# Will this change to a Trainium2 kernel pass its check?

The kernel runs 3 model parts in a row (loftr, citri, dsdec) on the 8 cores of one Trainium2 chip. It is written with Tile and Bass and kept as a source tree under src/, which a build step joins into one file. The check builds it, runs it in the instruction-level simulator with the race detector on, and compares the outputs with a reference. The source before the change passes.

## The change

~~~diff
--- a/src/citri/config.py
+++ b/src/citri/config.py
@@ -4,4 +4,5 @@
 CONV_N = 139
 NEXT = slice(117, 128, 2)
 VEC = dict(taps=0, g_a=88, b_a=96, b_up=104, b_down=112, b_sq=120, b_ex=121, ls=129)
+ORDER = (0, 4, 1, 5, 2, 6, 3, 7)
 
--- a/src/citri/conv.py
+++ b/src/citri/conv.py
@@ -1,4 +1,4 @@
-from src.citri.config import CONV_N, FIRST, OWN_IN, OWN_OUT, TAPS
+from src.citri.config import CONV_N, FIRST, ORDER, OWN_IN, OWN_OUT, TAPS
 from src.common.ops import OP, spread
 from src.common.gemm import product
 BANKS = (0, 1, 7)
@@ -10,24 +10,26 @@
     return n._replace(pool=n.pool + len(blocks))
 def edges(k, n):
     nc, a = k.nc, k.a
-    for engine, sem, first, m, e in ((nc.vector, k.dve, 128, 5, 2), (nc.gpsimd, k.pool, 122, 6, 3)):
-        engine.wait_ge(k.act, n.act)
-        engine.wait_ge(k.dve, n.dve)
-        engine.tensor_scalar(a.y0c[:, :, first:first + m], a.y0c[:, :, first:first + m], a.edge[:, e:e + 1], None, OP.mult).then_inc(sem, 1)
+    early, late = (128, 5, 2), (122, 6, 3)
+    for engine, sem, h, (first, m, e) in ((nc.gpsimd, k.pool, 0, early), (nc.gpsimd, k.pool, 0, late), (nc.vector, k.dve, 1, early), (nc.gpsimd, k.pool, 1, late)):
+        cols = a.y0c[:, 2 * h:2 * h + 2, first:first + m]
+        engine.wait_ge(k.act, n.act - 1 + h)
+        engine.wait_ge(k.dve, n.dve - 1 + h)
+        engine.tensor_scalar(cols, cols, a.edge[:, e:e + 1], None, OP.mult).then_inc(sem, 1)
     at = 0
     for first, m in (*OWN_IN, (150, 32)):
         nc.gpsimd.tensor_copy(a.y0o[:, :, at:at + m], a.y0c[:, :, first:first + m]).then_inc(k.pool, 1)
         at += m
-    return n._replace(dve=n.dve + 1, pool=n.pool + 4)
-def run(k, n):
+    ready = (((k.pool, n.pool + 2),), ((k.pool, n.pool + 3), (k.dve, n.dve + 1)))
+    return n._replace(dve=n.dve + 1, pool=n.pool + 6), ready
+def run(k, n, ready):
     nc, a = k.nc, k.a
-    nc.tensor.wait_ge(k.act, n.act)
-    nc.tensor.wait_ge(k.dve, n.dve)
-    nc.tensor.wait_ge(k.pool, n.pool - 3)
-    for b in range(8):
-        out = a.f32(BANKS[b // 3])[:, (b % 3) * CONV_N:(b % 3 + 1) * CONV_N]
+    for s, b in enumerate(ORDER):
+        for sem, value in ready[s // 4] if s % 4 == 0 else ():
+            nc.tensor.wait_ge(sem, value)
+        out = a.f32(BANKS[s // 3])[:, (s % 3) * CONV_N:(s % 3 + 1) * CONV_N]
         ins = product(k, out, ((a.diag[:, b, j, :], a.y0c[:, b % 4, FIRST + j:FIRST + j + CONV_N]) for j in range(TAPS)))
-        if b in (2, 5, 7):
+        if s in (2, 5, 7):
             ins.then_inc(k.pe, 1)
     return n._replace(pe=n.pe + 3)
 def parts(a, i):
--- a/src/citri/norm.py
+++ b/src/citri/norm.py
@@ -1,5 +1,5 @@
 from src.citri import conv
-from src.citri.config import VEC
+from src.citri.config import ORDER, VEC
 from src.common import consts, norms
 def run(k, n, pe):
     nc, a = k.nc, k.a
@@ -18,9 +18,10 @@
                      [(a.c2[:, s, :], a.c2q[:, s, :], 2 * i + 2) for i, s in enumerate(spans)])
     n = norms.deviation(k, n, a.ones10[:], 3, 128, [(a.c2q[:, b, :], n.act - 2 + b // 3) for b in range(8)], a.eps[:, 1:2], a.rs3[:])
     consts.warm(k, 6, 18)
-    return norms.scale(k, n, a.c2, a.rs3[:], a.h3, 128, a.vc2[:, VEC["g_a"]:VEC["g_a"] + 8])
+    return norms.scale(k, n, a.c2, a.rs3[:], a.h3, 128, a.vc2, [VEC["g_a"] + b for b in ORDER])
 def bias(k, n):
     k.nc.vector.wait_ge(k.act, n.act)
-    k.nc.vector.tensor_copy(k.a.h3[:, :, 128:129], k.a.vc2[:, VEC["b_a"]:VEC["b_a"] + 8].unsqueeze(2)).then_inc(k.dve, 1)
+    bias = k.a.vc2[:, VEC["b_a"]:VEC["b_a"] + 8].rearrange("p (h q) -> p q h", h=2)
+    k.nc.vector.tensor_copy(k.a.h3[:, :, 128].rearrange("p (q h) -> p q h", h=2), bias).then_inc(k.dve, 1)
     return n._replace(dve=n.dve + 1)
 
--- a/src/citri/up.py
+++ b/src/citri/up.py
@@ -1,4 +1,4 @@
-from src.citri.config import VEC
+from src.citri.config import ORDER, VEC
 from src.citri.pair import HALF
 from src.citri.plan import WUP
 from src.common import stream
@@ -13,8 +13,8 @@
         out = a.f32(o % 4)
         if o >= 4 or not own:
             nc.tensor.wait_ge(k.act, n.act + o - 3)
-        ready = [[(k.dve, n.dve - 7 + i), stream.landed(k, WUP + i // 4)] if own and o == 0 else [] for i in range(8)]
-        product(k, out[:, 0:width], ((block(a.wup, i, o), x[:, i, 0:width], *ready[i]) for i in range(8))).then_inc(k.pe, 1)
+        ready = [[(k.dve, n.dve - 7 + i), stream.landed(k, WUP + b // 4)] if own and o == 0 else [] for i, b in enumerate(ORDER)]
+        product(k, out[:, 0:width], ((block(a.wup, b, o), x[:, i, 0:width], *ready[i]) for i, b in enumerate(ORDER))).then_inc(k.pe, 1)
         if own:
             at = VEC["b_up"] + o
             nc.vector.wait_ge(k.pe, n.pe + o + 1)
--- a/src/common/norms.py
+++ b/src/common/norms.py
@@ -25,11 +25,10 @@
     nc.scalar.wait_ge(k.act, n.act + 1)
     nc.scalar.activation(out=rstd, in_=rstd, func=AF.Exp, scale=-0.5).then_inc(k.act, 1)
     return n._replace(pe=n.pe + 1, act=n.act + 2)
-def scale(k, n, c, rstd, out, width, gain):
+def scale(k, n, c, rstd, out, width, vectors, gains):
     nc = k.nc
     nc.vector.wait_ge(k.act, n.act)
-    blocks = c.shape[1]
-    for b in range(blocks):
-        nc.vector.scalar_tensor_tensor(out[:, b, 0:width], c[:, b, :], gain[:, b:b + 1], rstd, OP.mult, OP.mult).then_inc(k.dve, 1)
-    return n._replace(dve=n.dve + blocks)
+    for b, g in enumerate(gains):
+        nc.vector.scalar_tensor_tensor(out[:, b, 0:width], c[:, b, :], vectors[:, g:g + 1], rstd, OP.mult, OP.mult).then_inc(k.dve, 1)
+    return n._replace(dve=n.dve + len(gains))
 
--- a/src/loftr/mlp.py
+++ b/src/loftr/mlp.py
@@ -20,7 +20,7 @@
                      [(a.c1[:, 2 * h:2 * h + 2, :], a.c1q[:, 2 * h:2 * h + 2, :], h + 1) for h in range(2)])
     n = norms.deviation(k, n, a.ones5[:], 0, NP, [(a.c1q[:, b, :], n.act - 1 + b // 2) for b in range(4)], a.eps[:, 0:1], a.rs2[:])
     consts.warm(k, 1, 16)
-    return norms.scale(k, n, a.c1, a.rs2[:], a.h2, NP, a.vc1[:, VEC["g_m"]:VEC["g_m"] + 4])
+    return norms.scale(k, n, a.c1, a.rs2[:], a.h2, NP, a.vc1, [VEC["g_m"] + b for b in range(4)])
 def bias(k, n):
     k.nc.vector.wait_ge(k.act, n.act)
     k.nc.vector.tensor_copy(k.a.h2[:, :, NP:NP + 1], k.a.vc1[:, VEC["b_m"]:VEC["b_m"] + 4].unsqueeze(2)).then_inc(k.dve, 1)
@@ -49,14 +49,13 @@
         ins = product(k, out, ((block(a.wmdown, i, o), a.hid1[:, i, :], *[(k.act, n.act - 7 + i)] * (o == 0)) for i in range(8)), start=False, shared=True)
         if o % 2:
             ins.then_inc(k.pe, 1)
-    nc.vector.wait_ge(k.pe, n.pe + 1)
-    nc.scalar.wait_ge(k.pe, n.pe + 2)
     for o in range(4):
         src = a.f32(5 + o // 2)[:, (o % 2) * NP:(o % 2) * NP + NP]
         bias = a.vc1[:, VEC["b_mdown"] + o:VEC["b_mdown"] + o + 1]
-        if o < 2:
+        (nc.scalar if o % 2 else nc.vector).wait_ge(k.pe, n.pe + o // 2 + 1)
+        if o % 2:
+            nc.scalar.activation(out=a.y0c[:, o, :], in_=src, func=AF.Identity, bias=bias).then_inc(k.act, 1)
+        else:
             nc.vector.tensor_scalar(a.y0c[:, o, :], src, bias, None, OP.add).then_inc(k.dve, 1)
-        else:
-            nc.scalar.activation(out=a.y0c[:, o, :], in_=src, func=AF.Identity, bias=bias).then_inc(k.act, 1)
     return n._replace(pe=n.pe + 2, act=n.act + 2, dve=n.dve + 2)
 
--- a/src/schedule.py
+++ b/src/schedule.py
@@ -54,9 +54,9 @@
         n = mlp.down(k, n)
         stream.run(k, plan1.WMUP, load.weights(k, "w_mup", "w_mdown"))
         stream.run(k, plan2.WUP, load2.second(k, o.pe))
-        n = conv.edges(k, n)
+        n, ready = conv.edges(k, n)
         load3.latent(k)
-        n = c = conv.run(k, n)
+        n = c = conv.run(k, n, ready)
         n = r = out.turn(k, n)
         n = vectors.blank(k, n)
         n = norm2.run(k, n, c.pe)
~~~

## Review

The change reorders the eight blocks of the convolution, splits each edge mask by block pair and deals the y0c evacuation to vector and scalar by the parity of o. What does src/citri/conv.py do before the change in edges, run and parts?

~~~text
$ cat -n src/citri/conv.py | sed -n '1,39p'
1	from src.citri.config import CONV_N, FIRST, OWN_IN, OWN_OUT, TAPS
2	from src.common.ops import OP, spread
3	from src.common.gemm import product
4	BANKS = (0, 1, 7)
5	def diagonals(k, n, blocks):
6	    for b in blocks:
7	        taps = k.a.vc2[:, 0:88].rearrange("p (j b) -> p j b", b=8)[:, :, b]
8	        k.nc.gpsimd.affine_select(out=k.a.diag[:, b], in_=spread(taps, 2, 128), compare_op=OP.is_equal, fill=0.0, base=0,
9	                                  pattern=[[0, TAPS], [-1, 128]], channel_multiplier=1).then_inc(k.pool, 1)
10	    return n._replace(pool=n.pool + len(blocks))
11	def edges(k, n):
12	    nc, a = k.nc, k.a
13	    for engine, sem, first, m, e in ((nc.vector, k.dve, 128, 5, 2), (nc.gpsimd, k.pool, 122, 6, 3)):
14	        engine.wait_ge(k.act, n.act)
15	        engine.wait_ge(k.dve, n.dve)
16	        engine.tensor_scalar(a.y0c[:, :, first:first + m], a.y0c[:, :, first:first + m], a.edge[:, e:e + 1], None, OP.mult).then_inc(sem, 1)
17	    at = 0
18	    for first, m in (*OWN_IN, (150, 32)):
19	        nc.gpsimd.tensor_copy(a.y0o[:, :, at:at + m], a.y0c[:, :, first:first + m]).then_inc(k.pool, 1)
20	        at += m
21	    return n._replace(dve=n.dve + 1, pool=n.pool + 4)
22	def run(k, n):
23	    nc, a = k.nc, k.a
24	    nc.tensor.wait_ge(k.act, n.act)
25	    nc.tensor.wait_ge(k.dve, n.dve)
26	    nc.tensor.wait_ge(k.pool, n.pool - 3)
27	    for b in range(8):
28	        out = a.f32(BANKS[b // 3])[:, (b % 3) * CONV_N:(b % 3 + 1) * CONV_N]
29	        ins = product(k, out, ((a.diag[:, b, j, :], a.y0c[:, b % 4, FIRST + j:FIRST + j + CONV_N]) for j in range(TAPS)))
30	        if b in (2, 5, 7):
31	            ins.then_inc(k.pe, 1)
32	    return n._replace(pe=n.pe + 3)
33	def parts(a, i):
34	    out, at, m = [], 0, (3, 3, 2)[i]
35	    bank = a.f32(BANKS[i])[:, 0:m * CONV_N].rearrange("p (b c) -> p b c", b=m)
36	    for first, n in OWN_OUT:
37	        out.append((bank[:, :, first:first + n], slice(3 * i, 3 * i + m), slice(at, at + n), m))
38	        at += n
39	    return out
~~~

In which order do mlp.down, conv.edges, conv.run, norm and up run in src/schedule.py, and what stands between them?

~~~text
$ cat -n src/schedule.py | sed -n '1,80p'
1	from src.citri import conv, down, gate, pair, up
2	from src.citri import load as load2
3	from src.citri import norm as norm2
4	from src.citri import out as out2
5	from src.citri import plan as plan2
6	from src.common import consts, rows, stream
7	from src.common.kernel import START
8	from src.common.sections import close, section, solo
9	from src.dsdec import cache, context, final, latent, scores, vectors, weights
10	from src.dsdec import down as down3
11	from src.dsdec import load as load3
12	from src.dsdec import mlp as mlp3
13	from src.dsdec import oproj as oproj3
14	from src.dsdec import plan as plan3
15	from src.dsdec import query as query3
16	from src.loftr import kv, load, mlp, norm, oproj, out, query, state
17	from src.loftr import plan as plan1
18	def first(k):
19	    with section(k, "state", "01234567", plan1.STATE, ("state", 4, k.a.ssend[:])):
20	        load.start(k)
21	        n = consts.fixed(k, START)
22	        k.nc.tensor.wait_ge(k.dve, 1)
23	        consts.warm(k, 3, 60)
24	        n, ready = norm.run(k, n)
25	        n = p = kv.project(k, n, ready)
26	        consts.warm(k, 5, 12)
27	        n = kv.counts(k, n)
28	        n = kv.activate(k, n, p.pe)
29	        n = kv.state(k, n, k.mark.state)
30	        n = query.project(k, n)
31	        n = load2.taps(k, n)
32	        n = load2.columns(k, n)
33	        n = load.columns(k, n)
34	        n = consts.means(k, n)
35	        n = state.blank(k, n)
36	        consts.warm(k, 3, 24)
37	        close(k, n, "state")
38	    return n
39	def second(k, n):
40	    a = k.a
41	    with section(k, "dense", "01234567", plan1.DENSE + plan2.DENSE,
42	                 ("h3", 1, a.h3[:]), ("y0r", 1, a.y0r[:])):
43	        stream.behind(k, 1)
44	        n = vectors.columns(k, n)
45	        n = mlp.bias(k, n)
46	        n = norm2.bias(k, n)
47	        n = conv.diagonals(k, n, range(8))
48	        n = state.total(k, n)
49	        n = query.mix(k, n)
50	        n = o = oproj.run(k, n)
51	        n = mlp.norm(k, n)
52	        n = mlp.up(k, n)
53	        n = vectors.turn(k, n)
54	        n = mlp.down(k, n)
55	        stream.run(k, plan1.WMUP, load.weights(k, "w_mup", "w_mdown"))
56	        stream.run(k, plan2.WUP, load2.second(k, o.pe))
57	        n = conv.edges(k, n)
58	        load3.latent(k)
59	        n = c = conv.run(k, n)
60	        n = r = out.turn(k, n)
61	        n = vectors.blank(k, n)
62	        n = norm2.run(k, n, c.pe)
63	        k.nc.vector.wait_ge(k.dve, n.dve)
64	        k.nc.vector.nop().then_inc(k.mark.h3, 1)
65	        n = up.run(k, n, True)
66	        n = out.copy(k, n, r.pe)
67	        k.nc.vector.wait_ge(k.dve, n.dve)
68	        k.nc.vector.nop().then_inc(k.mark.y0r, 1)
69	        stream.run(k, plan3.WQ, load3.second(k))
70	        close(k, n, "dense")
71	    k.tc.no_sync_barrier()
72	    return n
73	def half(k, n):
74	    a = k.a
75	    pair.norm(k)
76	    with solo(k, "rows0", k.y0[:, :], a.y0r[:]):
77	        rows.send(k, out.places(k, k.y0), k.far.y0, k.sent.y0)
78	        k.nc.gpsimd.nop().then_inc(k.mark.rows0, 1)
79	    k.tc.no_sync_barrier()
80	    with section(k, "pair", "01234567", plan2.PAIR):
~~~

src/schedule.py lines 54 to 67 show conv.edges directly after mlp.down and two streams, then load3.latent, conv.run and out.turn, and conv.py lines 24 to 26 show the waits that leave with the change. What do src/loftr/mlp.py lines 1 to 61 show of the increments on act, dve and pe and of the banks used by norm, up and down?

~~~text
$ cat -n src/loftr/mlp.py | sed -n '1,61p'
1	from src.common import consts, norms, stream
2	from src.common.ops import AF, OP
3	from src.loftr.config import NP, VEC
4	from src.loftr.plan import WMDOWN, WMUP
5	from src.common.gemm import block, product
6	def norm(k, n):
7	    nc, a = k.nc, k.a
8	    half = [a.f32(5 + h)[:, 0:2 * NP].rearrange("p (b c) -> p b c", b=2) for h in range(2)]
9	    nc.vector.wait_ge(k.pe, n.pe - 1)
10	    nc.vector.tensor_copy(a.x1b[:, 0:2, :], half[0]).then_inc(k.dve, 1)
11	    nc.scalar.wait_ge(k.pe, n.pe)
12	    nc.scalar.copy(a.x1b[:, 2:4, :], half[1]).then_inc(k.act, 1)
13	    n = n._replace(act=n.act + 1, dve=n.dve + 1)
14	    consts.warm(k, 1, 6)
15	    nc.tensor.wait_ge(k.act, n.act)
16	    nc.tensor.wait_ge(k.dve, n.dve)
17	    n = norms.mean(k, n, a.ones5[:], 7, NP, [a.x1b[:, b, :] for b in range(4)], a.mu1[:])
18	    consts.warm(k, 1, 16)
19	    n = norms.center(k, n, [(half[h], a.c1[:, 2 * h:2 * h + 2, :], a.mu1[:], 2) for h in range(2)],
20	                     [(a.c1[:, 2 * h:2 * h + 2, :], a.c1q[:, 2 * h:2 * h + 2, :], h + 1) for h in range(2)])
21	    n = norms.deviation(k, n, a.ones5[:], 0, NP, [(a.c1q[:, b, :], n.act - 1 + b // 2) for b in range(4)], a.eps[:, 0:1], a.rs2[:])
22	    consts.warm(k, 1, 16)
23	    return norms.scale(k, n, a.c1, a.rs2[:], a.h2, NP, a.vc1[:, VEC["g_m"]:VEC["g_m"] + 4])
24	def bias(k, n):
25	    k.nc.vector.wait_ge(k.act, n.act)
26	    k.nc.vector.tensor_copy(k.a.h2[:, :, NP:NP + 1], k.a.vc1[:, VEC["b_m"]:VEC["b_m"] + 4].unsqueeze(2)).then_inc(k.dve, 1)
27	    return n._replace(dve=n.dve + 1)
28	def up(k, n):
29	    nc, a = k.nc, k.a
30	    stream.wait(nc.tensor, k, WMUP)
31	    for o in range(8):
32	        out = a.f32(1 + o % 4)
33	        if o >= 4:
34	            nc.tensor.wait_ge(k.act, n.act + o - 3)
35	        product(k, out[:, 0:NP + 1], ((block(a.wmup, i, o), a.h2[:, i, :], *[(k.dve, n.dve - 3 + i)] * (o == 0)) for i in range(4))).then_inc(k.pe, 1)
36	        at = VEC["b_mup"] + o
37	        nc.vector.wait_ge(k.pe, n.pe + o + 1)
38	        nc.vector.tensor_tensor(a.gb1[:, o:o + 1], out[:, NP:NP + 1], a.vc1[:, at:at + 1], OP.add).then_inc(k.dve, 1)
39	        nc.scalar.wait_ge(k.dve, n.dve + o + 1)
40	        nc.scalar.activation(out=a.hid1[:, o, :], in_=out[:, 0:NP], func=AF.Gelu_apprx_tanh, bias=a.gb1[:, o:o + 1]).then_inc(k.act, 1)
41	    return n._replace(pe=n.pe + 8, act=n.act + 8, dve=n.dve + 8)
42	def down(k, n):
43	    nc, a = k.nc, k.a
44	    stream.wait(nc.tensor, k, WMDOWN)
45	    nc.scalar.preload_act_table_set("natural_log_exp_and_others")
46	    for o in range(4):
47	        at = (o % 2) * NP
48	        out = a.f32(5 + o // 2)[:, at:at + NP]
49	        ins = product(k, out, ((block(a.wmdown, i, o), a.hid1[:, i, :], *[(k.act, n.act - 7 + i)] * (o == 0)) for i in range(8)), start=False, shared=True)
50	        if o % 2:
51	            ins.then_inc(k.pe, 1)
52	    nc.vector.wait_ge(k.pe, n.pe + 1)
53	    nc.scalar.wait_ge(k.pe, n.pe + 2)
54	    for o in range(4):
55	        src = a.f32(5 + o // 2)[:, (o % 2) * NP:(o % 2) * NP + NP]
56	        bias = a.vc1[:, VEC["b_mdown"] + o:VEC["b_mdown"] + o + 1]
57	        if o < 2:
58	            nc.vector.tensor_scalar(a.y0c[:, o, :], src, bias, None, OP.add).then_inc(k.dve, 1)
59	        else:
60	            nc.scalar.activation(out=a.y0c[:, o, :], in_=src, func=AF.Identity, bias=bias).then_inc(k.act, 1)
61	    return n._replace(pe=n.pe + 2, act=n.act + 2, dve=n.dve + 2)
~~~

mlp.py lines 44 to 48 put the down banks at 5 and 6. Which column ranges do FIRST, OWN_IN and OWN_OUT hold?

~~~text
$ cat -n src/citri/config.py | sed -n '1,6p'
1	TAPS = 11
2	OWN_IN, OWN_OUT = ((6, 116), (133, 12)), ((0, 116), (127, 12))
3	FIRST = 1
4	CONV_N = 139
5	NEXT = slice(117, 128, 2)
6	VEC = dict(taps=0, g_a=88, b_a=96, b_up=104, b_down=112, b_sq=120, b_ex=121, ls=129)
~~~

config.py line 2 gives OWN_IN columns 6 to 121 and 133 to 144, so the y0o copies leave out the masked columns 122 to 132. What do src/citri/norm.py lines 1 to 25 assume about the order of blocks in the banks, in c2 and in ub?

~~~text
$ cat -n src/citri/norm.py | sed -n '1,25p'
1	from src.citri import conv
2	from src.citri.config import VEC
3	from src.common import consts, norms
4	def run(k, n, pe):
5	    nc, a = k.nc, k.a
6	    for i, (engine, copy, sem) in enumerate(((nc.scalar, nc.scalar.copy, k.act), (nc.vector, nc.vector.tensor_copy, k.dve), (nc.scalar, nc.scalar.copy, k.act))):
7	        engine.wait_ge(k.pe, pe - 2 + i)
8	        for src, b, c, m in conv.parts(a, i):
9	            copy(a.ub[:, b, c], src).then_inc(sem, 1)
10	    n = n._replace(act=n.act + 4, dve=n.dve + 2)
11	    consts.warm(k, 2, 8)
12	    nc.tensor.wait_ge(k.act, n.act)
13	    nc.tensor.wait_ge(k.dve, n.dve)
14	    n = norms.mean(k, n, a.ones10[:], 2, 128, [a.ub[:, b, :] for b in range(8)], a.mu2[:])
15	    consts.warm(k, 6, 24)
16	    spans = (slice(0, 3), slice(3, 6), slice(6, 8))
17	    n = norms.center(k, n, [(src, a.c2[:, b, c], a.mu2[:, c], m) for i in range(3) for src, b, c, m in conv.parts(a, i)],
18	                     [(a.c2[:, s, :], a.c2q[:, s, :], 2 * i + 2) for i, s in enumerate(spans)])
19	    n = norms.deviation(k, n, a.ones10[:], 3, 128, [(a.c2q[:, b, :], n.act - 2 + b // 3) for b in range(8)], a.eps[:, 1:2], a.rs3[:])
20	    consts.warm(k, 6, 18)
21	    return norms.scale(k, n, a.c2, a.rs3[:], a.h3, 128, a.vc2[:, VEC["g_a"]:VEC["g_a"] + 8])
22	def bias(k, n):
23	    k.nc.vector.wait_ge(k.act, n.act)
24	    k.nc.vector.tensor_copy(k.a.h3[:, :, 128:129], k.a.vc2[:, VEC["b_a"]:VEC["b_a"] + 8].unsqueeze(2)).then_inc(k.dve, 1)
25	    return n._replace(dve=n.dve + 1)
~~~

What do src/citri/up.py lines 1 to 25 wait on for each block and which product order do they use?

~~~text
$ cat -n src/citri/up.py | sed -n '1,25p'
1	from src.citri.config import VEC
2	from src.citri.pair import HALF
3	from src.citri.plan import WUP
4	from src.common import stream
5	from src.common.gemm import block, product
6	from src.common.ops import AF, OP
7	def run(k, n, own):
8	    nc, a = k.nc, k.a
9	    x, hid, width = (a.h3, a.hid2, 129) if own else (a.h3p, a.hidp, 128)
10	    if not own:
11	        nc.tensor.wait_ge(k.pair.h3, HALF)
12	    for o in range(8):
13	        out = a.f32(o % 4)
14	        if o >= 4 or not own:
15	            nc.tensor.wait_ge(k.act, n.act + o - 3)
16	        ready = [[(k.dve, n.dve - 7 + i), stream.landed(k, WUP + i // 4)] if own and o == 0 else [] for i in range(8)]
17	        product(k, out[:, 0:width], ((block(a.wup, i, o), x[:, i, 0:width], *ready[i]) for i in range(8))).then_inc(k.pe, 1)
18	        if own:
19	            at = VEC["b_up"] + o
20	            nc.vector.wait_ge(k.pe, n.pe + o + 1)
21	            nc.vector.tensor_tensor(a.gb2[:, o:o + 1], out[:, 128:129], a.vc2[:, at:at + 1], OP.add).then_inc(k.dve, 1)
22	            nc.scalar.wait_ge(k.dve, n.dve + o + 1)
23	        nc.scalar.wait_ge(k.pe, n.pe + o + 1)
24	        nc.scalar.activation(out=hid[:, o, :], in_=out[:, 0:128], func=AF.Gelu_apprx_tanh, bias=a.gb2[:, o:o + 1]).then_inc(k.act, 1)
25	    return n._replace(pe=n.pe + 8, act=n.act + 8, dve=n.dve + (8 if own else 0))
~~~

norm.py and up.py showed per-slot use. schedule.py line 60 calls out.turn of src/loftr after conv.run. What do src/loftr/out.py lines 1 to 15 wait on before PE reads y0o, and which banks are written?

~~~text
$ cat -n src/loftr/out.py | sed -n '1,15p'
1	from src.common import transposes
2	def turn(k, n):
3	    nc, a = k.nc, k.a
4	    nc.tensor.wait_ge(k.pool, n.pool)
5	    for t, m in ((0, 128), (1, 32)):
6	        transposes.turn(k, 4 + t, ((a.y0o[:, b, t * 128:t * 128 + m], b * 128) for b in range(4))).then_inc(k.pe, 1)
7	    return n._replace(pe=n.pe + 2)
8	def copy(k, n, pe):
9	    for t, m in ((0, 128), (1, 32)):
10	        k.nc.vector.wait_ge(k.pe, pe - 1 + t)
11	        k.nc.vector.tensor_copy(k.a.y0r[:m, t, :], k.a.bf(4 + t)[:m, 0:512]).then_inc(k.dve, 1)
12	    return n._replace(dve=n.dve + 2)
13	def places(k, every):
14	    return [[(every[96 + 116 * r:212 + 116 * r, :], k.a.y0r[0:116, 0, :]), (every[12 * r:12 * r + 12, :], k.a.y0r[116:128, 0, :]),
15	               (every[1024 + 32 * r:1056 + 32 * r, :], k.a.y0r[0:32, 1, :])] for r in range(8)]
~~~

out.py line 4 waits for the full pool count before PE reads y0o. In mlp.down, after the change vector and scalar both read bank 5, and mlp.py lines 49 to 60 with the change give both engines only the PE count as a wait. Which files of lib/concourse hold the race detector?

~~~text
$ grep -rnE '[Rr]ace.?[Dd]etect|SemaphoreRace|semaphore race|race condition|data race' lib/concourse
(library or docs, not printed)
~~~

The grep pointed to lib/concourse/race_detector.pyi. What do its first lines say on races?

~~~text
$ cat -n lib/concourse/race_detector.pyi | sed -n '1,75p'
(library or docs, not printed)
~~~

race_detector.pyi lines 44 to 49 name a conflict of two unordered engines in one PSUM bank within one quadrant of 32 partitions, reads included. Which docs/ lines speak of PSUM access by two engines?

~~~text
$ grep -rnE 'PSUM (bank|read).*(engine|concurren|simultan|fault|fatal)|(same|one) PSUM bank|semaphore race|SemaphoreRace|[Rr]ace detector|RaceCondition' docs/trainium-docs
(library or docs, not printed)
~~~

The docs grep pointed to docs/trainium-docs/memories/02-psum.md lines 11, 189 and 206. Does that rule also cover two reads of different bytes, as vector and scalar would make in bank 5?

~~~text
$ cat -n docs/trainium-docs/memories/02-psum.md | sed -n '180,215p'
(library or docs, not printed)
~~~

The hazard is that vector and scalar read bank 5 for o 0 and 1, and bank 6 for o 2 and 3, unordered. 02-psum.md line 206 says that the detector reports accesses of two engines to one bank and quadrant that nothing orders, whichever bytes they touch. Does src/common/sections.py make a critical section?

~~~text
$ cat -n src/common/sections.py | sed -n '1,10p'
1	CLOSERS = 4
2	def section(k, name, banks, names, *ready):
3	    done = {(getattr(k.fin, name), CLOSERS): k.a.pick(names, banks)} | {(getattr(k.mark, m), value): [tensor] for m, value, tensor in ready}
4	    return k.tc.tile_critical(name=name, done=done)
5	def solo(k, mark, *tensors):
6	    return k.tc.tile_critical(name=mark, done={(getattr(k.mark, mark), 1): list(tensors)})
7	def close(k, n, name):
8	    for engine, sem, count in ((k.nc.tensor, k.pe, n.pe), (k.nc.scalar, k.act, n.act), (k.nc.vector, k.dve, n.dve), (k.nc.gpsimd, k.pool, n.pool)):
9	        engine.wait_ge(sem, count)
10	        engine.nop().then_inc(getattr(k.fin, name), 1)
~~~

sections.py lines 2 to 6 show that the dense section is a tc.tile_critical body, likely with no bank ordering added. Does the run report vector and scalar in bank 5 or bank 6 without an order between them?

## Verdict

1. The change permutes the convolution blocks, splits the edge masks by block pair, and moves the y0c evacuation in mlp.down to vector for even o and scalar for odd o.
2. Order: ORDER gives b % 4 = 0,0,1,1 and then 2,2,3,3. The first mask pair on gpsimd waits for act n.act - 1 and dve n.dve - 1, so PE has blocks 0 and 1 at pool n.pool + 2; blocks 2 and 3 wait for pool n.pool + 3 and dve n.dve + 1. Three masks plus three copies give pool + 6, which out.py line 4 awaits.
3. y0o: config.py line 2 and the copy of columns 150 to 181 leave out the masked columns 122 to 132.
4. Values: gains, the bias column and wup rows follow ORDER.
5. PSUM: mlp.py line 55 places o 0 and 1 in bank 5 and o 2 and 3 in bank 6. Before, vector alone read bank 5 and scalar alone bank 6. Now both engines read each bank after the same PE count, and neither waits for the other.
6. race_detector.pyi lines 44 to 49 and 02-psum.md line 206 make that a PsumBankConflict, reads included, whatever the bytes. sections.py line 4 opens a tile_critical body, and none of the lines read adds an order. This weighs most: data race, likely in bank 5.

Forecast: data race.

## The check

~~~text
tile_stack_loftr_citri_dsdec.py: 49 modules, 1550 lines
E   concourse.bass_interp.WorkerRaceCondition: Worker process crashed during simulation: 1 (exit code 1), 2 (exit code 1), 3 (exit code 1), 4 (exit code 1), 5 (exit code 1), 6 (exit code 1), 7 (exit code 1), 8 (exit code 1)
E   Worker 1 raised bass_rust.PsumBankConflict: PSUM bank conflict (core 0): Activation READ(bank5) and the earlier DVE READ(bank5) both use PSUM bank 5, partitions 0-31, and nothing orders them: the earlier instruction is DVE instruction #57 and engine Activation is only synchronized with DVE instructions through #53. Two engines may not access one 2048-byte PSUM bank within the same 32-partition quadrant at the same time, reads included and whether or not their bytes overlap (here partitions 0-127 on DVE and 0-127 on Activation): the bank is one single-ported RAM per partition and the hardware does not arbitrate. On trn2 the NEFF runs to completion and NRT reports TRAINIUM_NC_ERROR_TYPE_PSUM_COLLISION (NRT_EXEC_COMPLETED_WITH_ERR, code 1004), a colliding read can return corrupted data and a colliding Activation or DVE write is mostly dropped; measured for every pairing of a PE write, an Activation read or write and a DVE read or write in one block, clean across quadrants and across banks. Order the two with a semaphore wait, or put them on different banks. (neuron-cc's scheduler fe
E   Prior Instruction I-908 : DVE TensorScalarPtr wait:S[at_pe]>=33 out=[dt.bfloat16@timed_kernel/y0c_168_set:[[728, 128], [1, 182]]] in=[dt.float32@bank5_set:[[512, 128], [1, 182]], dt.float32@timed_kernel/vc1_104_set+24:[[28, 128], [1, 1]]] op0=AluOpType.add reverse0=False op1=AluOpType.bypass reverse1=False apply_transpose=False is_tensor_scalar_addr=False is_scalar_tensor_tensor=False is_tensor_tensor_scan=False negate_second_output=False  update:S[at_dve]++1 layer=timed_kernel
E   Current Instruction I-910 : ACT Activation wait:S[at_pe]>=33 out=[dt.bfloat16@timed_kernel/y0c_168_set+182:[[728, 128], [1, 182]]] in=[dt.float32@bank5_set+182:[[512, 128], [1, 182]], dt.float32@timed_kernel/vc1_104_set+25:[[28, 128], [1, 1]], 1, 0] func=ActivationFunctionType.Identity  update:S[at_act]++1 layer=timed_kernel
E   Prior READ AP: PhysicalAccessPattern(ap=[[512, 128], [1, 182]], offset=0, dtype=dt.float32, dynamic_ap_info=None, memref='bank5', memsetref='bank5_set', shape_register=None, bass_ap=None)
E   Current READ AP: PhysicalAccessPattern(ap=[[512, 128], [1, 182]], offset=182, dtype=dt.float32, dynamic_ap_info=None, memref='bank5', memsetref='bank5_set', shape_register=None, bass_ap=None)
E   Prior Instruction Traceback:
E     File "test_sim_stack_loftr_citri_dsdec.py", line 1161, in test_tile_stack_loftr_citri_dsdec
E       _rtest()
E     File "test_sim_stack_loftr_citri_dsdec.py", line 867, in test_tile_stack_loftr_citri_dsdec
E       _ret = tile_stack_loftr_citri_dsdec_kernel(tc, ins, outs)
E     File "src/main.py:9, in tile_stack_loftr_citri_dsdec_kernel
E       schedule__run(common_kernel__Kernel(tc, ins, outs))
E     File "src/schedule.py:154, in schedule__run
E       n = schedule__second(k, n)
E     File "src/schedule.py:54, in schedule__second
E       n = loftr_mlp__down(k, n)
E     File "src/loftr/mlp.py:59, in loftr_mlp__down
E       nc.vector.tensor_scalar(a.y0c[:, o, :], src, bias, None, common_ops__OP.add).then_inc(k.dve, 1)
E   Current Instruction Traceback:
E     File "test_sim_stack_loftr_citri_dsdec.py", line 1161, in test_tile_stack_loftr_citri_dsdec
E       _rtest()
E     File "test_sim_stack_loftr_citri_dsdec.py", line 867, in test_tile_stack_loftr_citri_dsdec
E       _ret = tile_stack_loftr_citri_dsdec_kernel(tc, ins, outs)
E     File "src/main.py:9, in tile_stack_loftr_citri_dsdec_kernel
E       schedule__run(common_kernel__Kernel(tc, ins, outs))
E     File "src/schedule.py:154, in schedule__run
E       n = schedule__second(k, n)
E     File "src/schedule.py:54, in schedule__second
E       n = loftr_mlp__down(k, n)
E     File "src/loftr/mlp.py:57, in loftr_mlp__down
E       nc.scalar.activation(out=a.y0c[:, o, :], in_=src, func=common_ops__AF.Identity, bias=bias).then_inc(k.act, 1)
E   (The other workers' errors are in this exception's `raised`, and on stderr.)
1 failed
~~~

## Finding the cause

The run reports vector mlp.py line 59 and scalar line 57 reading bank 5 after at_pe 33, with nothing ordering them, which answers the question for bank 5; bank 6 is not in the message. Does a scalar wait on the vector read of the same bank remove the conflict in both banks?

PsumBankConflict names I-908, the vector tensor_scalar of y0c block 0 at src/loftr/mlp.py line 59, and I-910, the scalar activation of block 1 at line 57. Both read bank 5, at offsets 0 and 182, and both wait for at_pe 33. The scalar engine was synchronized with vector through instruction 53, while the other read was instruction 57. The new line choosing scalar for odd o and vector for even o set it off; before, vector read bank 5 and scalar bank 6. The same pattern holds for bank 6 with o 2 and 3. In down, the vector increments are n.dve + 1 for o = 0 and n.dve + 2 for o = 2, so n.dve + o // 2 + 1 orders scalar after the vector read of its bank.

~~~diff
--- a/src/loftr/mlp.py
+++ b/src/loftr/mlp.py
@@ -54,6 +54,7 @@
         bias = a.vc1[:, VEC["b_mdown"] + o:VEC["b_mdown"] + o + 1]
         (nc.scalar if o % 2 else nc.vector).wait_ge(k.pe, n.pe + o // 2 + 1)
         if o % 2:
+            nc.scalar.wait_ge(k.dve, n.dve + o // 2 + 1)
             nc.scalar.activation(out=a.y0c[:, o, :], in_=src, func=AF.Identity, bias=bias).then_inc(k.act, 1)
         else:
             nc.vector.tensor_scalar(a.y0c[:, o, :], src, bias, None, OP.add).then_inc(k.dve, 1)
~~~

The kernel likely passes: scalar reads bank 5 after vector increment n.dve + 1 and bank 6 after n.dve + 2, vector waits for no scalar increment inside down, so no cycle arises there, and the early start of the convolution on blocks 0 and 1 stays.

~~~text
tile_stack_loftr_citri_dsdec.py: 49 modules, 1551 lines
Relative error of output 0 in the simulator: 2.717e-03
Relative error of output 1 in the simulator: 3.251e-03
Relative error of output 2 in the simulator: 4.535e-03
1 passed
~~~

## Why

In src/loftr/mlp.py, the changed down gives even o to vector and odd o to scalar, while o // 2 still picks the PSUM bank. For o 0 and 1 both engines therefore read bank 5 after the same wait, at_pe 33, at offsets 0 and 182, and nothing ordered the two reads. The first run raised PsumBankConflict for them, at lines 59 and 57. With a scalar wait on k.dve for n.dve + o // 2 + 1 before each activation, the kernel passed. Bank 6 has the same pattern for o 2 and 3, but the patch ordered both banks at once, so the runs do not isolate bank 6.

When down moved its PSUM results to y0c, vector and scalar reading bank 5 without an order failed; one engine per bank held, and so did scalar waiting for vector's increment in each bank.

Read before the verdict: src/citri/conv.py:1-39, src/schedule.py:1-80, src/loftr/mlp.py:1-61, src/citri/config.py:1-6, src/citri/norm.py:1-25, src/citri/up.py:1-25, src/loftr/out.py:1-15, lib/concourse/race_detector.pyi:1-75, docs/trainium-docs/memories/02-psum.md:180-215, src/common/sections.py:1-10.
